# Will this change to a Trainium2 kernel pass its check?

The kernel runs 3 model parts in a row (amd135, samvit, qwen05) on the 8 cores of one Trainium2 chip. It is written with Tile and Bass and kept as a source tree under src/, which a build step joins into one file. The check builds it, runs it in the instruction-level simulator with the race detector on, and compares the outputs with a reference. The source before the change passes.

## The change

~~~diff
--- a/src/amd135/attention.py
+++ b/src/amd135/attention.py
@@ -6,7 +6,7 @@
 from src.common.matmul import accumulate
 from src.common.order import copy_on
 from src.common.routes import PAIR
-BY_ACT = (1, 2, 4, 7, 10)
+BY_ACT = (1, 2, 4, 5, 7, 10)
 BLOCKS = (3, 2, 1, 0)
 SLOTS = (2, 1, 0)
 UNITS = [(j, slot) for j in BLOCKS for slot in SLOTS]
--- a/src/samvit/ffn.py
+++ b/src/samvit/ffn.py
@@ -9,9 +9,9 @@
     def __init__(self, env, talk):
         self.env, self.talk, a = env, talk, env.arena
         self.hT, self.hidT = [a["s.n2.hT"], a["s.other.hT"]], [a[f"s.hid{i}T"] for i in range(2)]
-        self.pre, self.hid = ([a[f"s.{n}{i}"] for i in range(2)] for n in ("pre", "hid"))
+        self.pre, self.hid = ([a[f"s.{n}{i}"] for i in range(count)] for n, count in (("pre", 2), ("hid", 3)))
         self.there, self.back = a["s.there"], a["s.back"]
-        self.ps, self.halves = {}, [0, 0]
+        self.ps, self.sums, self.out = {}, {}, 0
     def do(self, pieces):
         for p in pieces.split():
             getattr(self, p[0])(int(p[1:]))
@@ -33,12 +33,12 @@
         g, pre = ORDER[k][1], self.pre[k % 2]
         bias = self.env.arena["s.b_up"][:, g * HALF : (g + 1) * HALF]
         self.env.dve.tensor_tensor(out=pre[:], in0=self.ps[k][:], in1=bias, op=ALU.add)
-        self.env.act.activation(self.hid[k % 2][:], pre[:], ACT.Gelu_apprx_tanh)
+        self.env.act.activation(self.hid[k % 3][:], pre[:], ACT.Gelu_apprx_tanh)
     def F(self, k):
         who, g = ORDER[k]
         ps = self.env.arena.banks("s.psH", 5, [P, BLOCKS, P], BF16)
         for b in range(BLOCKS):
-            self.env.pe.transpose(ps[:, b, :], self.hid[k % 2][:, b * P : (b + 1) * P], self.env.consts.ident[:])
+            self.env.pe.transpose(ps[:, b, :], self.hid[k % 3][:, b * P : (b + 1) * P], self.env.consts.ident[:])
         self.env.act.copy(self.hidT[who][:, g * BLOCKS : (g + 1) * BLOCKS, :], ps[:])
     def D(self, i):
         env, who = self.env, (OTHER, OWN)[i // 2]
@@ -46,15 +46,18 @@
         ps, hidT = env.arena.banks("s.ps_down", 7 - i // 2, [P, hi - lo], F32), self.hidT[who]
         w = [env.stream.get(f"s.w_down{g}") for g in range(GROUPS)]
         accumulate(env, ps[:], [(hidT[:, c, :], w[c // BLOCKS][:, c % BLOCKS, lo:hi]) for c in range(hidT.shape[1])])
-        self.halves[who] += 1
-        if who == OTHER:
-            env.dve.tensor_copy(out=self.there[:, lo:hi], in_=ps[:])
-            if self.halves[who] == 2:
-                ffn.share(self.talk, "y", self.there[:], self.back[:])
+        self.sums[i] = ps
+        if len(self.sums) == 4:
+            env.stream.free(*(f"s.w_down{g}" for g in range(GROUPS)))
+    def C(self, i):
+        cols = slice(*column_groups(D)[i % 2])
+        if i < 2:
+            self.env.dve.tensor_copy(out=self.there[:, cols], in_=self.sums[i][:])
+            self.out += 1
         else:
-            env.residual.add(ps[:], slice(lo, hi))
-        if sum(self.halves) == 4:
-            env.stream.free(*(f"s.w_down{g}" for g in range(GROUPS)))
+            self.env.residual.add(self.sums[i][:], cols)
+        if i < 2 and self.out == 2:
+            ffn.share(self.talk, "y", self.there[:], self.back[:])
     def end(self, y, cols):
         env = self.env
         env.dve.tensor_tensor(out=y[:, cols], in0=self.back[:, cols], in1=env.arena["x"][:, cols], op=ALU.add)
--- a/src/samvit/plan.py
+++ b/src/samvit/plan.py
@@ -36,7 +36,7 @@
         b("other.hT", (P, CHUNKS, P), BF16, qkv, HIDDEN),
         *(b(f"hid{i}T", (P, FH // P, P), BF16, ffn, DOWN) for i in range(2)),
         *(b(f"pre{i}", (P, 512), F32, ffn, HIDDEN) for i in range(2)),
-        *(b(f"hid{i}", (P, 512), BF16, ffn, HIDDEN) for i in range(2)),
+        *(b(f"hid{i}", (P, 512), BF16, ffn, HIDDEN) for i in range(3)),
         b("there", (P, D), F32, HIDDEN, "q.out"),
         b("back", (P, D), F32, qkv, DOWN),
     ]
--- a/src/schedule.py
+++ b/src/schedule.py
@@ -32,7 +32,7 @@
 from src.samvit.ffn import Ffn
 STAGES = ["setup", *amd_plan.STAGES, *sam_plan.STAGES, *qwen_plan.STAGES]
 LIMIT = 206 * 1024
-FILL = dict(norm="P5", products="A4 F3 A5 F4 D1", turned="F5", scores="D0")
+FILL = dict(norm="A4 P5", products="A5 F3", turn="F4", turned="F5", scores="D1", part1="C1", gather="D0 C0")
 BY_HAND = {ENG.PE, ENG.Activation, ENG.DVE, ENG.SP, ENG.Pool}
 def prepare(env, sbuf, psum):
     bufs = [Buf("x", (P, D), F32, "setup", "q.merge"), *consts.buffers(STAGES[-1]), *root.buffers("setup", STAGES[-1])]
@@ -127,7 +127,7 @@
         env.stream.hold(a["q.all"][:, 0, :].bitcast(BF16))
         handover.store(env, a["a.y"][:], a["a.yall"], env.outs[0])
         for i, (lo, hi) in enumerate(column_groups(SAM_D)):
-            ffn.do(f"D{2 + i}")
+            ffn.do(f"D{2 + i} C{2 + i}")
             ffn.end(a["s.y"], slice(lo, hi))
             handover.rows_to_root(talk, f"y1.{i}", a["s.y"][:, lo:hi], a[f"s.yall{i}"])
         qwen_ffn.run(env)
~~~

## Review

The change moves feed-forward pieces of the SAM part between fill points, adds a third hid buffer and delays PSUM copies. The first question is how src/samvit/ffn.py defines the pieces P, A, F, D and the order ORDER.

~~~text
$ cat -n src/samvit/ffn.py | sed -n '1,75p'
1	from src.common import ffn, norm
2	from src.common.env import ACT, ALU, BF16, F32, P
3	from src.common.ffn import OTHER, OWN
4	from src.common.matmul import HALF, accumulate, column_groups
5	from src.samvit.config import D, EPS, GROUPS
6	ORDER = ((OWN, 0), (OWN, 1), (OTHER, 0), (OTHER, 1), (OTHER, 2), (OWN, 2))
7	BLOCKS = HALF // P
8	class Ffn:
9	    def __init__(self, env, talk):
10	        self.env, self.talk, a = env, talk, env.arena
11	        self.hT, self.hidT = [a["s.n2.hT"], a["s.other.hT"]], [a[f"s.hid{i}T"] for i in range(2)]
12	        self.pre, self.hid = ([a[f"s.{n}{i}"] for i in range(2)] for n in ("pre", "hid"))
13	        self.there, self.back = a["s.there"], a["s.back"]
14	        self.ps, self.halves = {}, [0, 0]
15	    def do(self, pieces):
16	        for p in pieces.split():
17	            getattr(self, p[0])(int(p[1:]))
18	    def norm(self):
19	        env, col = self.env, lambda n: lambda c: self.env.columns["s"].col(n, c)
20	        norm.ln_features(env, "s.n2", env.arena["x"], col("g_m"), col("b_m"), EPS, (4, 5))
21	    def share(self):
22	        env, x = self.env, self.env.arena["x"]
23	        ffn.share(self.talk, "hT", self.hT[OWN][:], self.hT[OTHER][:])
24	        env.pool.tensor_tensor(out=x[:], in0=x[:], in1=env.arena["s.b_down"][:], op=ALU.add)
25	    def P(self, k):
26	        who, g = ORDER[k]
27	        w, ps = self.env.stream.get(f"s.w_up{g}"), self.env.arena.banks("s.psU", 6 + k % 2, [P, HALF], F32)
28	        accumulate(self.env, ps[:], [(self.hT[who][:, c, :], w[:, c, :]) for c in range(w.shape[1])])
29	        self.ps[k] = ps
30	        if k == len(ORDER) - 1:
31	            self.env.stream.free(*(f"s.w_up{i}" for i in range(GROUPS)))
32	    def A(self, k):
33	        g, pre = ORDER[k][1], self.pre[k % 2]
34	        bias = self.env.arena["s.b_up"][:, g * HALF : (g + 1) * HALF]
35	        self.env.dve.tensor_tensor(out=pre[:], in0=self.ps[k][:], in1=bias, op=ALU.add)
36	        self.env.act.activation(self.hid[k % 2][:], pre[:], ACT.Gelu_apprx_tanh)
37	    def F(self, k):
38	        who, g = ORDER[k]
39	        ps = self.env.arena.banks("s.psH", 5, [P, BLOCKS, P], BF16)
40	        for b in range(BLOCKS):
41	            self.env.pe.transpose(ps[:, b, :], self.hid[k % 2][:, b * P : (b + 1) * P], self.env.consts.ident[:])
42	        self.env.act.copy(self.hidT[who][:, g * BLOCKS : (g + 1) * BLOCKS, :], ps[:])
43	    def D(self, i):
44	        env, who = self.env, (OTHER, OWN)[i // 2]
45	        lo, hi = column_groups(D)[i % 2]
46	        ps, hidT = env.arena.banks("s.ps_down", 7 - i // 2, [P, hi - lo], F32), self.hidT[who]
47	        w = [env.stream.get(f"s.w_down{g}") for g in range(GROUPS)]
48	        accumulate(env, ps[:], [(hidT[:, c, :], w[c // BLOCKS][:, c % BLOCKS, lo:hi]) for c in range(hidT.shape[1])])
49	        self.halves[who] += 1
50	        if who == OTHER:
51	            env.dve.tensor_copy(out=self.there[:, lo:hi], in_=ps[:])
52	            if self.halves[who] == 2:
53	                ffn.share(self.talk, "y", self.there[:], self.back[:])
54	        else:
55	            env.residual.add(ps[:], slice(lo, hi))
56	        if sum(self.halves) == 4:
57	            env.stream.free(*(f"s.w_down{g}" for g in range(GROUPS)))
58	    def end(self, y, cols):
59	        env = self.env
60	        env.dve.tensor_tensor(out=y[:, cols], in0=self.back[:, cols], in1=env.arena["x"][:, cols], op=ALU.add)
~~~

D puts i=0 and i=1 in bank 7 and i=2 and i=3 in bank 6 (line 46), and P uses banks 6 and 7 (line 27), F bank 5 (line 39). The question is which fill pieces FILL in src/schedule.py names for each slot.

~~~text
$ cat -n src/schedule.py | sed -n '1,80p'
1	from src import windows
2	from src.amd135 import attention as amd_attention
3	from src.amd135 import ffn as amd_ffn
4	from src.amd135 import merge as amd_merge
5	from src.amd135 import plan as amd_plan
6	from src.amd135 import qkv as amd_qkv
7	from src.amd135 import setup as amd_setup
8	from src.amd135.config import D, LAYERS
9	from src.common import consts, handover, root
10	from src.common.arena import Arena, Buf
11	from src.common.env import BF16, ENG, F32, P
12	from src.common.exchange import Exchange
13	from src.common.flow import Flow
14	from src.common.matmul import column_groups
15	from src.common.residual import Residual
16	from src.common.stream import Stream
17	from src.qwen05 import attention as qwen_attention
18	from src.qwen05 import ffn as qwen_ffn
19	from src.qwen05 import inputs as qwen_inputs
20	from src.qwen05 import merge as qwen_merge
21	from src.qwen05 import output as qwen_output
22	from src.qwen05 import plan as qwen_plan
23	from src.qwen05 import qkv as qwen_qkv
24	from src.qwen05 import setup as qwen_setup
25	from src.samvit import attention as sam_attention
26	from src.samvit import merge as sam_merge
27	from src.samvit import plan as sam_plan
28	from src.samvit import qkv as sam_qkv
29	from src.samvit import setup as sam_setup
30	from src.samvit.config import D as SAM_D
31	from src.samvit.early import Early
32	from src.samvit.ffn import Ffn
33	STAGES = ["setup", *amd_plan.STAGES, *sam_plan.STAGES, *qwen_plan.STAGES]
34	LIMIT = 206 * 1024
35	FILL = dict(norm="P5", products="A4 F3 A5 F4 D1", turned="F5", scores="D0")
36	BY_HAND = {ENG.PE, ENG.Activation, ENG.DVE, ENG.SP, ENG.Pool}
37	def prepare(env, sbuf, psum):
38	    bufs = [Buf("x", (P, D), F32, "setup", "q.merge"), *consts.buffers(STAGES[-1]), *root.buffers("setup", STAGES[-1])]
39	    bufs += [*amd_plan.buffers(), *sam_plan.buffers(), *qwen_plan.buffers()]
40	    env.arena = a = Arena(sbuf, psum, bufs, STAGES, LIMIT)
41	    env.stream = Stream(env, a.top, LIMIT - a.top)
42	    env.exchange = Exchange(env)
43	    env.flow = Flow(env, "flow")
44	def run(env):
45	    a = env.arena
46	    env.consts = consts.Consts(env)
47	    for i in range(2):
48	        env.sp.dma_start(out=a[f"a0.x{i}"][:], in_=env.ins["amd135_x"][i * P : (i + 1) * P, :])
49	    amd_setup.inputs(env)
50	    amd, sam, qwen = windows.plan(env)
51	    env.stream.open(amd[0]["first"][:1])
52	    amd_setup.later_inputs(env)
53	    env.stream.open(amd[0]["first"][1:])
54	    env.consts.parity(env)
55	    amd_qkv.warm(env, 10)
56	    env.columns["a"].turn(5)
57	    env.rank_on_sp = env.sp.partition_id()
58	    amd_setup.own_rows(env)
59	    sam_setup.own_columns(env)
60	    env.residual = Residual(env, a["x"])
61	    env.residual.restart(a["a0.xb"][:])
62	    amd_layer(env, 0, amd[0], a["a1.xb"], first_extras)
63	    amd_layer(env, 1, amd[1], a["a.y"], second_extras)
64	    sam_and_qwen(env, sam, qwen)
65	def first_extras(env, stage):
66	    if stage == "sends":
67	        sam_setup.flips(env)
68	        amd_setup.masks(env)
69	    elif stage == "arrivals":
70	        sam_setup.position_bias(env)
71	        amd_setup.tables(env, "own")
72	        env.residual.settle()
73	    elif stage == "attention":
74	        sam_setup.inputs(env)
75	    elif stage == "hidden":
76	        sam_setup.repeat_rows(env)
77	def second_extras(env, stage):
78	    if stage == "arrivals":
79	        env.columns["s"].turn(5)
80	        env.columns["e"].turn(5)
~~~

The question here is which calls in lines 80 to 150 pass FILL and drive the pieces that FILL leaves out.

~~~text
$ cat -n src/schedule.py | sed -n '80,150p'
80	        env.columns["e"].turn(5)
81	    elif stage == "attention":
82	        qwen_setup.inputs(env)
83	def amd_layer(env, l, window, out, extras):
84	    partner = ("n1T", "nst1") if l else ()
85	    targets = [env.arena[f"a{l}.{n}"] for n in (*partner, "v", "qT", "kT", "mixed", "h1T", "fst1", "back")]
86	    with env.exchange.open(targets, (*(("n", "nst") if l else ()), "k", "v", "q", "mix", "hT", "st", "y")) as talk:
87	        values = amd_qkv.run(env, l, talk, lambda: extras(env, "sends"))
88	        extras(env, "arrivals")
89	        env.stream.hold(values[:, 0, :])
90	        env.stream.open(window["attention"])
91	        extras(env, "attention")
92	        amd_attention.run(env, l, talk)
93	        amd_merge.run(env, l, window["merge"])
94	        amd_ffn.run(env, l, talk, out, window["hidden"], lambda: extras(env, "hidden"))
95	def sam_and_qwen(env, sam, qwen):
96	    a = env.arena
97	    names = ("s.kT1", "s.v1", "s.other.hT", "s.back", "a.yall", "s.yall0", "s.yall1", "e.rows", "e.res", "e.parts", "q.all", "q.parts")
98	    sends = ("k", "v", "hT", "y", "y0", "rows", "res", "eparts", "y1.0", "y1.1", "all", "parts")
99	    with env.exchange.open([a[n] for n in names], sends) as talk:
100	        sam_qkv.run(env, talk, a["a.y"], sam["start"], lambda: qwen_setup.turn_cache(env))
101	        env.stream.hold(a["s.v1"][:, :P])
102	        env.stream.open(sam["attention"])
103	        sam_merge.add_bias(env)
104	        sam_attention.run(env)
105	        handover.rows_to_root(talk, "y0", a["a.y"][:], a["a.yall"])
106	        sam_merge.run(env, sam["merge"])
107	        ffn, early = Ffn(env, talk), Early(env, talk)
108	        early.pick_residual()
109	        ffn.norm()
110	        early.give_rows(a["s.n2.hT"][:])
111	        ffn.share()
112	        early.give_residual()
113	        env.stream.open(sam["early"], thin=True)
114	        ffn.do("P0 A0 P1")
115	        early.up()
116	        ffn.do("F0 A1")
117	        early.down()
118	        ffn.do("P2 F1 A2 P3 F2 A3 P4")
119	        talk.arrive_at_root([handover.rows_at_root(a["a.yall"], "y0")])
120	        early.arrive(qwen_inputs.residual(env))
121	        fill = lambda slot: ffn.do(FILL.get(slot, ""))
122	        first = qwen_qkv.run(env, fill)
123	        env.stream.open(qwen["input"], first)
124	        env.stream.open(qwen["later"])
125	        qwen_attention.run(env, fill)
126	        qwen_merge.run(env, talk, fill)
127	        env.stream.hold(a["q.all"][:, 0, :].bitcast(BF16))
128	        handover.store(env, a["a.y"][:], a["a.yall"], env.outs[0])
129	        for i, (lo, hi) in enumerate(column_groups(SAM_D)):
130	            ffn.do(f"D{2 + i}")
131	            ffn.end(a["s.y"], slice(lo, hi))
132	            handover.rows_to_root(talk, f"y1.{i}", a["s.y"][:, lo:hi], a[f"s.yall{i}"])
133	        qwen_ffn.run(env)
134	        qwen_output.send(env, talk)
135	        talk.arrive_at_root([handover.rows_at_root(a[f"s.yall{i}"], f"y1.{i}") for i in range(2)])
136	        for i, (lo, hi) in enumerate(column_groups(SAM_D)):
137	            handover.store(env, a["s.y"][:, lo:hi], a[f"s.yall{i}"], env.outs[1][:, lo:hi])
138	        qwen_output.run(env, talk)
~~~

Lines 121 to 132 of src/schedule.py show that the fill slots come from src/qwen05 qkv, attention and merge. The question is which slot names the code calls and on which lines.

~~~text
$ grep -rnE fill src
src/qwen05/setup.py:16:    pool.affine_select(out=pick[:], in_=pick[:], compare_op=ALU.not_equal, fill=1.0, base=-1, pattern=[[-2, SEQS]], channel_multiplier=1)
src/qwen05/setup.py:22:        pool.affine_select(out=lo, in_=lo, compare_op=ALU.not_equal, fill=-1.0, base=-(E * h + n), pattern=[[-1, n]], channel_multiplier=1)
src/qwen05/setup.py:23:        pool.affine_select(out=hi, in_=hi, compare_op=ALU.not_equal, fill=1.0, base=-(E * h), pattern=[[-1, n]], channel_multiplier=1)
src/qwen05/merge.py:6:def run(env, talk, fill):
src/qwen05/merge.py:15:    normed(env, "g_m", row[:, :HALF_ROW].bitcast(BF16).rearrange("p (c b) -> p c b", b=MINE), lambda: fill("norm2"))
src/qwen05/merge.py:18:    fill("gather")
src/qwen05/attention.py:7:def run(env, fill):
src/qwen05/attention.py:9:    s, new = _scores(env, fill)
src/qwen05/attention.py:23:        fill(f"part{n}")
src/qwen05/attention.py:28:def _scores(env, fill):
src/qwen05/attention.py:42:            fill("turned")
src/qwen05/attention.py:45:    fill("scores")
src/qwen05/qkv.py:5:def run(env, fill):
src/qwen05/qkv.py:8:    first = normed(env, "g_a", hT[:], lambda: fill("norm"))
src/qwen05/qkv.py:18:    fill("products")
src/qwen05/qkv.py:23:    _turn(env, fill)
src/qwen05/qkv.py:25:def _turn(env, fill):
src/qwen05/qkv.py:31:    fill("turn")
src/samvit/setup.py:31:        pool.affine_select(out=out, in_=out, compare_op=ALU.not_equal, fill=value, base=-31, pattern=[[1, 32]], channel_multiplier=1)
src/schedule.py:121:        fill = lambda slot: ffn.do(FILL.get(slot, ""))
src/schedule.py:122:        first = qwen_qkv.run(env, fill)
src/schedule.py:125:        qwen_attention.run(env, fill)
src/schedule.py:126:        qwen_merge.run(env, talk, fill)
~~~

The question here is where every PSUM bank is requested, so that each bank 5, 6 and 7 user can be set against the later copies of D.

~~~text
$ grep -rnE 'banks\(|def bank|\.bank\b' src
src/qwen05/output.py:18:    ps = a.banks("q.psY", 0, [SEQS, CHUNKS, P], BF16)
src/qwen05/inputs.py:10:    ps = a.banks("q.psN", 1, [P, CHUNKS, MINE], F32)
src/qwen05/setup.py:47:            ps = a.banks("q.psK", 4 + (2 * b + h) % 2, [P, half, P], BF16)
src/qwen05/merge.py:10:    ps = a.banks("q.psO", 0, [P, CHUNKS, MINE], F32)
src/qwen05/attention.py:16:            turned = env.arena.banks("q.psP", 6, [P, BLOCKS // 2, MINE * KV, 32], BF16)
src/qwen05/attention.py:31:    new = a.banks("q.Sn", 4, [P, 1], F32)
src/qwen05/attention.py:38:        s.append(a.banks("q.S", n, [P, PART], F32))
src/qwen05/attention.py:57:    ps = a.banks("q.psPn", 5, [MINE, P], BF16)
src/qwen05/attention.py:67:    o = a.banks("q.O", 5, [P, MINE, G], F32)
src/qwen05/attention.py:80:    ps = a.banks("q.psI", 4, [P, MINE * G], F32)
src/qwen05/ffn.py:11:        ps[n] = a.banks(f"q.ps_{n}", 2 + i, [P, FC, SEQS], F32)
src/qwen05/ffn.py:21:    out = a.banks("q.ps_down", 4, [P, CHUNKS, SEQS], F32)
src/qwen05/qkv.py:10:    ps = a.banks("q.psQ", 2, [P, G + 1, MINE], F32)
src/qwen05/qkv.py:16:    psv = a.banks("q.psV", 3, [MINE, P], F32)
src/qwen05/qkv.py:29:    ps = a.banks("q.psR", 0, [P, G + 1, MINE], F32)
src/samvit/setup.py:41:            ps = a.banks("s.psB", k, [P, 4, P], F32)
src/samvit/merge.py:16:    out = project_banks(env, "s.ps_o", 0, mixT, [env.stream.get("s.w_o")])
src/samvit/early.py:19:        self.psX = env.arena.banks("e.psX", 1, [P, CHUNKS, SEQS], F32)
src/samvit/early.py:34:        ps = env.arena.banks("e.psE", 0, [P, BLOCKS, SEQS], F32)
src/samvit/early.py:48:        ps = env.arena.banks("e.psD", 0, [P, CHUNKS, SEQS], F32)
src/samvit/attention.py:18:        self.s = [[a.banks("s.S", 2 * k + i, [P, 2, P], F32) for i in range(2)] for k in range(2)]
src/samvit/attention.py:19:        self.psP = [a.banks("s.psP", 4 + k, [P, 4, P], BF16) for k in range(2)]
src/samvit/attention.py:20:        self.o = a.banks("s.O", 6, [P, HEADS, E], F32)
src/samvit/ffn.py:27:        w, ps = self.env.stream.get(f"s.w_up{g}"), self.env.arena.banks("s.psU", 6 + k % 2, [P, HALF], F32)
src/samvit/ffn.py:39:        ps = self.env.arena.banks("s.psH", 5, [P, BLOCKS, P], BF16)
src/samvit/ffn.py:46:        ps, hidT = env.arena.banks("s.ps_down", 7 - i // 2, [P, hi - lo], F32), self.hidT[who]
src/samvit/qkv.py:28:    ps = env.arena.banks(f"s.ps_{n}", bank, [P, D], F32)
src/common/transpose.py:4:    ps = env.arena.banks(name, bank, [P, len(blocks), P], BF16)
src/common/arena.py:54:    def banks(self, name, first, shape, dtype):
src/common/columns.py:18:        ps = env.arena.banks(f"{self.pre}.psC", bank, [P, P], BF16)
src/common/ffn.py:11:    for engine, (cols, ps) in zip(("act", "dve"), project_banks(env, f"{pre}.ps_down", banks[OTHER], hidT[OTHER], weights)):
src/common/ffn.py:14:    out = project_banks(env, f"{pre}.ps_down", banks[OWN], hidT[OWN], weights)
src/common/matmul.py:12:def project_banks(env, name, bank, hT, weights):
src/common/matmul.py:15:        ps = env.arena.banks(name, bank + k, [P, hi - lo], F32)
src/common/hidden.py:10:        self.ps = [[a.banks(f"{pre}.psU", b, [P, HALF], F32) for b in pair] for pair in banks]
src/common/hidden.py:11:        self.psH = [a.banks(f"{pre}.psH", b, [P, BLOCKS, P], BF16) for b in folds]
src/amd135/merge.py:14:    out = project_banks(env, pre + "ps_o", 0, mixT, [env.stream.get(pre + "w_o")])
src/amd135/attention.py:21:        self.s = [a.banks(pre + "S", 2 * k, [P, KEYS], F32) for k in range(2)]
src/amd135/attention.py:22:        self.psP = [a.banks(pre + "psP", 4 + k, [P, 8, P], BF16) for k in range(2)]
src/amd135/attention.py:23:        self.o = [a.banks(pre + "O", 6 + k, [P, MINE, E], F32) for k in range(2)]
(43 lines in all)
~~~

The question here is how src/qwen05/attention.py, run at line 125 of src/schedule.py, calls fill and which banks and engines surround each call.

~~~text
$ cat -n src/qwen05/attention.py | sed -n '1,80p'
1	from src.common.activate import ready
2	from src.common.env import ACT, ALU, BF16, F32, P
3	from src.qwen05.config import BLOCKS, E, G, KV, MINE, PAST, SCALE, group, half
4	COMBOS = [(b, k) for b in range(MINE) for k in range(KV)]
5	PART = 512
6	PARTS = PAST // PART
7	def run(env, fill):
8	    st, axis = env.arena["q.st"], env.axis
9	    s, new = _scores(env, fill)
10	    least, sums, inv = st[:, 26:27], st[:, 30:35], st[:, 36:37]
11	    env.dve.tensor_scalar(out=least, in0=st[:, 25:26], scalar1=-SCALE, scalar2=None, op0=ALU.mult)
12	    for n in range(PARTS):
13	        cols = slice(n * PART, (n + 1) * PART)
14	        env.act.activation(env.arena["q.probs"][:, cols], s[n][:], ACT.Exp, scale=SCALE, bias=least, accum_out=sums[:, n : n + 1])
15	        if n % 2 == 0:
16	            turned = env.arena.banks("q.psP", 6, [P, BLOCKS // 2, MINE * KV, 32], BF16)
17	        _turn(env, n, turned)
18	        if n == 0:
19	            env.act.activation(sums[:, 4:5], new[:], ACT.Exp, scale=SCALE, bias=least)
20	            _new_token(env, sums[:, 4:5])
21	        if n % 2:
22	            _leave(env, n // 2, turned)
23	        fill(f"part{n}")
24	    env.dve.reduce_sum(out=st[:, 35:36], in_=sums, axis=axis.X)
25	    env.dve.reciprocal(out=inv, in_=st[:, 35:36])
26	    env.dve.tensor_scalar(out=env.arena["q.invE"][:], in0=env.arena["q.places"][:], scalar1=inv, scalar2=None, op0=ALU.mult)
27	    _mix(env)
28	def _scores(env, fill):
29	    a, st, axis = env.arena, env.arena["q.st"], env.axis
30	    qT, kT, kn = a["q.qT"], a["q.kT"], a["q.kn"]
31	    new = a.banks("q.Sn", 4, [P, 1], F32)
32	    for b, k in COMBOS:
33	        env.pe.matmul(new[group(b, k), :], qT[half(k), b, :], kn[half(k), b : b + 1], start=True, stop=True)
34	    top, s = st[:, 20:25], []
35	    env.dve.tensor_copy(out=top[:, 4:5], in_=new[:])
36	    for n in range(PARTS):
37	        cols = slice(n * PART, (n + 1) * PART)
38	        s.append(a.banks("q.S", n, [P, PART], F32))
39	        for b, k in COMBOS:
40	            env.pe.matmul(s[n][group(b, k), :], qT[half(k), b, :], kT[half(k), b, cols], start=True, stop=True)
41	        if n == 0:
42	            fill("turned")
43	        env.dve.reduce_max(out=top[:, n : n + 1], in_=s[n][:], axis=axis.X)
44	    ready(env, ACT.Exp)
45	    fill("scores")
46	    env.dve.reduce_max(out=st[:, 25:26], in_=top, axis=axis.X)
47	    return s, new
48	def _turn(env, n, turned):
49	    per = PART // P
50	    for i in range(per):
51	        block = n * per + i
52	        out = turned[:, block % (BLOCKS // 2)].rearrange("p c g -> p (c g)")
53	        env.pe.transpose(out, env.arena["q.probs"][:, block * P : (block + 1) * P], env.consts.ident[:])
54	def _new_token(env, p):
55	    a = env.arena
56	    env.dve.tensor_scalar(out=a["q.pn"][:], in0=a["q.mine"][:], scalar1=p, scalar2=None, op0=ALU.mult)
57	    ps = a.banks("q.psPn", 5, [MINE, P], BF16)
58	    env.pe.transpose(ps[:], a["q.pn"][:], env.consts.ident[:])
59	    env.dve.tensor_copy(out=a["q.pnT"][:], in_=ps[:])
60	def _leave(env, h, turned):
61	    blocks = slice(h * BLOCKS // 2, (h + 1) * BLOCKS // 2)
62	    env.dve.tensor_copy(out=env.arena["q.pT"][:, blocks], in_=turned[:, :, :, :G])
63	def _mix(env):
64	    a, v = env.arena, env.stream.get("q.v")
65	    pT, vn = a["q.pT"], a["q.vn"]
66	    rows = a["q.pnT"][:].rearrange("t (b k g) -> t k b g", b=MINE, k=KV)
67	    o = a.banks("q.O", 5, [P, MINE, G], F32)
68	    for k in range(KV):
69	        env.pe.matmul(o[half(k)], vn[:, half(k)], rows[:, k, :, :G], start=True, stop=False, skip_group_check=True)
70	    for n in range(BLOCKS):
71	        for b, k in COMBOS:
72	            last = n == BLOCKS - 1
73	            env.pe.matmul(o[half(k), b, :], v[:, b, k, n * E : (n + 1) * E], pT[:, n, KV * b + k, :], start=False, stop=last, skip_group_check=True)
74	        if n == BLOCKS // 2:
75	            _spread(env)
76	    inv = a["q.invF"][:].rearrange("p (b g) -> p b g", b=MINE)
77	    env.dve.tensor_tensor(out=a["q.mixT"][:], in0=o[:], in1=inv, op=ALU.mult)
78	def _spread(env):
79	    a = env.arena
80	    ps = a.banks("q.psI", 4, [P, MINE * G], F32)
~~~

The question here is how src/qwen05/merge.py, run at line 126 of src/schedule.py, calls fill and which banks and exchanges surround each call.

~~~text
$ cat -n src/qwen05/merge.py | sed -n '1,80p'
1	from src.common.activate import ready
2	from src.common.env import ACT, ALU, BF16, F32, P
3	from src.common.matmul import accumulate
4	from src.qwen05.config import CHUNKS, G, HALF_ROW, MINE
5	from src.qwen05.inputs import normed, residual
6	def run(env, talk, fill):
7	    a = env.arena
8	    x, row, mixT = residual(env), a["q.row"], a["q.mixT"]
9	    w = env.stream.get("q.w_o")
10	    ps = a.banks("q.psO", 0, [P, CHUNKS, MINE], F32)
11	    for m in range(CHUNKS):
12	        accumulate(env, ps[:, m, :], [(w[:, g, m * P : (m + 1) * P], mixT[:, :, g]) for g in range(G)])
13	    env.stream.free("q.w_o")
14	    env.dve.tensor_tensor(out=x, in0=ps[:], in1=x, op=ALU.add)
15	    normed(env, "g_m", row[:, :HALF_ROW].bitcast(BF16).rearrange("p (c b) -> p c b", b=MINE), lambda: fill("norm2"))
16	    ready(env, ACT.Silu)
17	    talk.gather("all", a["q.all"][:], row[:], "R p f -> S p R f")
18	    fill("gather")
~~~

The slots run in the order norm, products, turn, turned, scores, part1, gather, so D1 and D0 share bank 7 with C1 between them, and share y moves behind gather all. Hazards: bank 7 release, hid lifetimes, there lifetime, send order, BY_ACT. Which stages bound the SAM buffers in src/samvit/plan.py?

~~~text
$ cat -n src/samvit/plan.py | sed -n '1,70p'
1	from src.common import columns
2	from src.common.arena import Buf
3	from src.common.env import BF16, CORES, F32, P
4	from src.common.matmul import column_groups
5	from src.samvit.config import CHUNKS, D, FH, HEADS
6	STAGES = ["s.qkv", "s.attn", "s.merge", "s.ffn"]
7	LOADED, TURNED = "a0.attn", "a1.qkv"
8	HIDDEN, DOWN = "q.attn", "q.merge"
9	def buffers():
10	    b = lambda n, shape, dtype, first, last=None: Buf("s." + n, shape, dtype, first, last or first)
11	    qkv, attn, merge, ffn = STAGES
12	    return [
13	        *columns.buffers("s", LOADED, TURNED, ffn),
14	        *columns.buffers("eb", "a0.qkv", TURNED, ffn),
15	        *_early(),
16	        b("b_rows", (1, 5 * D + FH), BF16, LOADED, "a0.ffn"),
17	        *(b(f"b_{n}", (P, D), BF16, "a0.ffn", last) for n, last in (("q", qkv), ("k", qkv), ("v", qkv), ("o", merge), ("down", ffn))),
18	        b("b_up", (P, FH), BF16, "a0.ffn", HIDDEN),
19	        b("table", (32, HEADS, 480), BF16, "setup", "a0.qkv"),
20	        b("flips", (32, 4, 32), BF16, "a0.qkv"),
21	        b("bias", (P, HEADS, 2, P), BF16, "a0.qkv", attn),
22	        b("y", (P, D), BF16, DOWN, "q.out"),
23	        *(b(f"yall{i}", (P, CORES - 1, hi - lo), BF16, qkv, "q.out") for i, (lo, hi) in enumerate(column_groups(D))),
24	        b("mixed", (P, D), BF16, attn, merge),
25	        b("mixT", (P, CHUNKS, P), BF16, merge),
26	        b("ast", (P, 64), F32, attn),
27	        b("qT", (P, CHUNKS, P), BF16, qkv, attn),
28	        *(b(f"{n}.sb", (P, D), BF16, qkv) for n in "qk"),
29	        *(b(f"kT{i}", (P, CHUNKS, P), BF16, qkv, ("q.out", attn)[i]) for i in range(2)),
30	        *(b(f"v{i}", (P, D), BF16, qkv, ("q.out", attn)[i]) for i in range(2)),
31	        *(b(f"low{i}", (P, 2, 256), F32, attn) for i in range(3)),
32	        b("seen", (P, 1), BF16, attn),
33	        *(b(f"probs{i}", (P, 2, 256), BF16, attn) for i in range(2)),
34	        *(b(f"pT{i}", (P, 4, P), BF16, attn) for i in range(2)),
35	        *(x for n, s in (("n1", qkv), ("n2", ffn)) for x in (b(n + ".xn", (P, D), BF16, s), b(n + ".hT", (P, CHUNKS, P), BF16, s, "q.out" if n == "n2" else s), b(n + ".stats", (P, 16), F32, s))),
36	        b("other.hT", (P, CHUNKS, P), BF16, qkv, HIDDEN),
37	        *(b(f"hid{i}T", (P, FH // P, P), BF16, ffn, DOWN) for i in range(2)),
38	        *(b(f"pre{i}", (P, 512), F32, ffn, HIDDEN) for i in range(2)),
39	        *(b(f"hid{i}", (P, 512), BF16, ffn, HIDDEN) for i in range(2)),
40	        b("there", (P, D), F32, HIDDEN, "q.out"),
41	        b("back", (P, D), F32, qkv, DOWN),
42	    ]
43	def _early():
44	    b = lambda n, shape, dtype, first="s.ffn", last="q.in": Buf("e." + n, shape, dtype, first, last)
45	    return [
46	        b("h", (P, CHUNKS, 16), BF16, last="q.out"),
47	        b("rows", (P, CHUNKS, 16), BF16, "s.qkv"),
48	        b("xs", (P, CORES, CHUNKS, 2), F32, last="q.out"),
49	        b("res", (P, CHUNKS, 2), F32, "s.qkv"),
50	        b("pre", (P, 3, 16), F32),
51	        b("hid", (P, 3, 16), BF16),
52	        b("part", (P, CORES, CHUNKS, 2), F32, last="q.out"),
53	        b("parts", (P, CORES, CHUNKS, 2), F32, "s.qkv"),
54	        b("y", (P, CHUNKS, 2), BF16, "q.in"),
55	    ]
~~~

src/samvit/plan.py bounds there to q.attn up to q.out and hid to s.ffn up to q.attn. The question here is how src/common/arena.py places buffers by stage and how banks, at line 54, makes a PSUM tile.

~~~text
$ cat -n src/common/arena.py | sed -n '1,80p'
1	from dataclasses import dataclass
2	from src.common.env import BANK, BF16
3	ALIGN, BURST = 32, 256
4	SMALL = 1536
5	def aligned(n, size):
6	    a = BURST if size >= BURST else ALIGN
7	    return -(-n // a) * a
8	@dataclass(frozen=True)
9	class Buf:
10	    name: str
11	    shape: tuple
12	    dtype: object
13	    first: str
14	    last: str
15	    @property
16	    def bytes(self):
17	        n = 2 if self.dtype == BF16 else 4
18	        for d in self.shape[1:]:
19	            n *= d
20	        return aligned(n, n)
21	def place(bufs, stages):
22	    at = {s: i for i, s in enumerate(stages)}
23	    end = lambda b: at[b.last] + (b.bytes <= SMALL)
24	    done, offsets = [], {}
25	    for b in sorted(bufs, key=lambda b: -b.bytes):
26	        lo, hi = at[b.first], end(b)
27	        assert lo <= hi, b
28	        alive = sorted((offsets[o.name], o.bytes) for o in done if at[o.first] <= hi and lo <= end(o))
29	        start = 0
30	        for o, size in alive:
31	            if start + b.bytes <= o:
32	                break
33	            start = max(start, aligned(o + size, b.bytes))
34	        assert b.name not in offsets, b.name
35	        offsets[b.name] = start
36	        done.append(b)
37	    return offsets, aligned(max(offsets[b.name] + b.bytes for b in bufs), BURST)
38	class Arena:
39	    def __init__(self, sbuf, psum, bufs, stages, limit):
40	        self.sbuf, self.psum = sbuf, psum
41	        self.bufs = {b.name: b for b in bufs}
42	        self.offsets, self.top = place(bufs, stages)
43	        self.limit = limit
44	        self.tiles = {}
45	        self.count = 0
46	    def __getitem__(self, name):
47	        if name not in self.tiles:
48	            b = self.bufs[name]
49	            self.tiles[name] = self.sbuf.tile(list(b.shape), b.dtype, name=name.replace(".", "_"), offset=self.offsets[name])
50	        return self.tiles[name]
51	    def at(self, name, shape, dtype, offset):
52	        assert offset >= self.top, (name, offset, self.top)
53	        return self.sbuf.tile(list(shape), dtype, name=name.replace(".", "_"), offset=offset)
54	    def banks(self, name, first, shape, dtype):
55	        self.count += 1
56	        return self.psum.tile(list(shape), dtype, name=f"{name.replace('.', '_')}_{self.count}", offset=first * BANK)
~~~

Arena placement sorts by bytes, so a 1024-byte hid2 (512 BF16 columns) can shift only equal or smaller buffers; arena.py line 23 keeps small buffers one stage more. The question here is how src/common/exchange.py orders sends, semaphores and arrivals, since share y moves from before gather all to after it.

~~~text
$ cat -n src/common/exchange.py | sed -n '1,80p'
1	from contextlib import contextmanager
2	from concourse import bass
3	from src.common.env import CORES
4	from src.common.routes import PAIR, arms, engines
5	GROUP = [list(range(CORES))]
6	PORT = 4
7	TARGETS = 4
8	def transfers(rank, to, lanes, dst, src, end):
9	    out, rows = [], src.shape[0] // len(lanes)
10	    assert rows % PORT == 0, (src.shape, lanes)
11	    for i, e in enumerate(lanes):
12	        pieces = []
13	        for k in range(rows // PORT):
14	            first = rows * i + PORT * ((k + rank + to) % (rows // PORT))
15	            group = slice(first, first + PORT)
16	            pieces.append(([bass.Src(src[group])], [end(dst[group])]))
17	        out.append(bass.RemoteDMATransfer(dma_engine_mask=1 << e, pieces=pieces))
18	    return out
19	class Talk:
20	    def __init__(self, env, cc, names):
21	        self.env, self.cc = env, cc
22	        self.arrive = dict(zip(names, cc.sems))
23	        self.local, self.spread = cc.sems[len(names) :]
24	        self.sent = []
25	    def send(self, name, moves, width=PAIR, last=False):
26	        self.sent.append((moves, abs(width)))
27	        for rank, places in arms(self.env):
28	            out = [self._transfers(name, rank, to, places[to], width, dst, src) for to, dst, src in moves(rank)]
29	            for k in range(0, len(out), TARGETS):
30	                self.cc.remote_dma_fused([t for ts in out[k : k + TARGETS] for t in ts], local_sem=self.local)
31	            if last:
32	                self._wait_for_reads(rank)
33	    def arrive_at_root(self, waits, last=False):
34	        for rank, _ in arms(self.env):
35	            if last:
36	                self._wait_for_reads(rank)
37	            for name, count, acquire in waits if rank == 0 else []:
38	                self.wait(name, count, acquire)
39	    def _wait_for_reads(self, rank):
40	        done = [(width, src) for moves, width in self.sent for _, _, src in moves(rank)]
41	        if done:
42	            self.cc.wait_inc(self.local, sum(w for w, _ in done), acquire_for_writing=[s for _, s in done], block_collective=True)
43	    def _transfers(self, name, rank, to, at, width, dst, src):
44	        end = lambda ap: bass.Dst(ap, rid=at.rid, pnc=at.pnc, write_sem=self.arrive[name].sem)
45	        return transfers(rank, to, engines(rank, to, width), dst, src, end)
46	    def gather(self, name, dst, src, pattern):
47	        cc = self.cc
48	        n = cc.remote_dma_broadcast_einops(dst, src, remote_sem=self.arrive[name], repeat=pattern, local_sem=self.spread)
49	        cc.wait_inc(self.spread, self.env.pool.remote_dma_broadcast_local_sem_inc, acquire_for_writing=[src], block_collective=True)
50	        self.wait(name, n, [dst])
51	    def wait(self, name, n, acquire):
52	        self.cc.wait_inc(self.arrive[name], n, acquire=acquire)
53	class Exchange:
54	    def __init__(self, env):
55	        self.env = env
56	    @contextmanager
57	    def open(self, outs, names):
58	        args = dict(replica_groups=GROUP, sems=len(names) + 2, shared_outs=[o[:] for o in outs], alternate_barrier_sems=True)
59	        with self.env.tc.collective(**args) as cc:
60	            yield Talk(self.env, cc, names)
~~~

The question here is what BY_ACT decides in src/amd135/attention.py, since unit 5 moves to the Activation engine.

~~~text
$ cat -n src/amd135/attention.py | sed -n '1,80p'
1	from src.amd135.config import E, KEYS, MINE, SCALE, heads, key_blocks, query, rows
2	from src.common import softmax
3	from src.common.activate import ready
4	from src.common.chain import Chain
5	from src.common.env import ACT, BF16, CORES, F32, P
6	from src.common.matmul import accumulate
7	from src.common.order import copy_on
8	from src.common.routes import PAIR
9	BY_ACT = (1, 2, 4, 7, 10)
10	BLOCKS = (3, 2, 1, 0)
11	SLOTS = (2, 1, 0)
12	UNITS = [(j, slot) for j in BLOCKS for slot in SLOTS]
13	TURNS = {"score": 2, "lower": 3, "rise": 2, "turn": 2, "leave": 2}
14	class Causal(Chain):
15	    def __init__(self, env, l):
16	        super().__init__(env, len(UNITS), TURNS)
17	        a, pre = env.arena, f"a{l}."
18	        self.kT, self.v, self.qT, self.st = (a[pre + n] for n in ("kT", "v", "qT", "ast"))
19	        some = lambda n, count: [a[f"{pre}{n}{i}"] for i in range(count)]
20	        self.low, self.probs, self.pT, self.out = some("low", 3), some("probs", 2), some("pT", 2), some("mix", 4)
21	        self.s = [a.banks(pre + "S", 2 * k, [P, KEYS], F32) for k in range(2)]
22	        self.psP = [a.banks(pre + "psP", 4 + k, [P, 8, P], BF16) for k in range(2)]
23	        self.o = [a.banks(pre + "O", 6 + k, [P, MINE, E], F32) for k in range(2)]
24	        self.mask, self.finished = a["a.mask"], {}
25	    def keys(self, u):
26	        return key_blocks(*UNITS[u]) * P
27	    def col(self, u, k):
28	        j, i = UNITS[u]
29	        c = 16 * j + 4 * k + i
30	        return self.st[:, c : c + 1]
31	    def leaver(self, u):
32	        return "act" if u in BY_ACT else "dve"
33	    def _products(self, u):
34	        j, slot = UNITS[u]
35	        part, n, out = rows(slot), key_blocks(j, slot), []
36	        for b in range(0, n, 4):
37	            e = min(b + 4, n)
38	            args = (self.s[u % 2][:, b * P : e * P], self.qT[part, query(j, slot), :], self.kT[part, b:e, :])
39	            out.append(lambda args=args: self.env.pe.matmul(*args, start=True, stop=True))
40	        return out
41	    def score(self, u):
42	        return [m() for m in self._products(u)][-1]
43	    def score_pair(self, u):
44	        self.flow.wait("pe", *(self.marks["lower"][w - 2] for w in (u, u + 1) if w >= 2))
45	        steps = [m for pair in zip(self._products(u), self._products(u + 1)) for m in pair]
46	        last = [m() for m in steps][-1]
47	        self.marks["score"][u] = self.marks["score"][u + 1] = ("pe", self.flow.mark("pe", last))
48	    def lower(self, u):
49	        n = self.keys(u)
50	        mask = self.mask[:, int(UNITS[u][1] == 1), KEYS - n :]
51	        return softmax.masked_low(self.env, self.s[u % 2][:, :n], mask, self.low[u % 3][:, :n], self.col(u, 0), SCALE)
52	    def rise(self, u):
53	        n = self.keys(u)
54	        return softmax.exponentials(self.env, self.low[u % 3][:, :n], self.col(u, 0), self.probs[u % 2][:, :n], self.col(u, 1))
55	    def turn(self, u):
56	        for b in range(key_blocks(*UNITS[u])):
57	            m = self.env.pe.transpose(self.psP[u % 2][:, b, :], self.probs[u % 2][:, b * P : (b + 1) * P], self.env.consts.ident[:])
58	        return m
59	    def leave(self, u):
60	        n = key_blocks(*UNITS[u])
61	        return copy_on(self.env, self.leaver(u), self.pT[u % 2][:, :n, :], self.psP[u % 2][:, :n, :])
62	    def mix(self, u):
63	        j, slot = UNITS[u]
64	        pairs = [(self.pT[u % 2][:, b, :], self.v[:, b, rows(slot)]) for b in range(key_blocks(j, slot))]
65	        return accumulate(self.env, self.o[j % 2][:, slot, :], pairs, last=True)
66	    def go_mix(self, u):
67	        j, slot = UNITS[u]
68	        self.go("mix", u, *([self.finished[j + 2]] if slot == SLOTS[0] and j + 2 in self.finished else []))
69	    def finish(self, j):
70	        st, last = self.st[:, 16 * j : 16 * j + 16], UNITS.index((j, SLOTS[-1]))
71	        self.flow.wait("dve", self.marks["mix"][last], self.marks["rise"][last])
72	        self.flow.follow("dve", self.env.dve.reciprocal(out=st[:, 8:11], in_=st[:, 4:7]))
73	        inv = st[:, 8 : 8 + MINE].unsqueeze(2).broadcast_to([P, MINE, E])
74	        m = softmax.scale_heads(self.env, self.out[j][:], self.o[j % 2][:], inv)
75	        self.finished[j] = ("dve", self.flow.mark("dve", m))
76	    def order(self):
77	        self.score_pair(0)
78	        self.go("lower", 0), self.go("lower", 1)
79	        self.go("score", 2)
80	        self.go("lower", 2)
~~~

UNITS has 12 units and leaver sends unit 5 to act under the change. The question here is which waits go in src/common/chain.py adds for leave, and whether they depend on the engine that BY_ACT picks.

~~~text
$ cat -n src/common/chain.py | sed -n '1,80p'
1	class Chain:
2	    ENGINE = {"score": "pe", "lower": "dve", "rise": "act", "turn": "pe", "mix": "pe"}
3	    READS = {"lower": "score", "rise": "lower", "turn": "rise", "leave": "turn", "mix": "leave"}
4	    FREED = {"score": "lower", "lower": "rise", "rise": "turn", "turn": "leave", "leave": "mix"}
5	    def __init__(self, env, units, turns):
6	        self.env, self.flow, self.units, self.turns = env, env.flow, units, turns
7	        self.marks = {s: {} for s in (*self.ENGINE, "leave")}
8	    def engine(self, stage, u):
9	        return self.ENGINE.get(stage) or self.leaver(u)
10	    def leaver(self, u):
11	        raise NotImplementedError
12	    def go(self, stage, u, *more):
13	        if not 0 <= u < self.units:
14	            return
15	        e, need = self.engine(stage, u), list(more)
16	        if stage in self.READS:
17	            need.append(self.marks[self.READS[stage]][u])
18	        if stage in self.FREED and u >= self.turns[stage]:
19	            need.append(self.marks[self.FREED[stage]][u - self.turns[stage]])
20	        self.flow.wait(e, *need)
21	        self.marks[stage][u] = (e, self.flow.mark(e, getattr(self, stage)(u)))
22	    def section(self, name, order, tiles):
23	        done = {}
24	        with self.env.tc.tile_critical(name=name, done=done):
25	            self.flow.begin()
26	            order()
27	            for (engine, count), some in tiles():
28	                done.setdefault((self.flow.sems[engine], count), []).extend(t[:] for t in some)
~~~

Lines 12 to 21 of chain.py make a leave wait by mark on the turn of its unit and, from unit 2 on, on the mix of two units before, whether act or dve runs it. Whether the libraries set a rule on unfinished sends was not read and stays open. The question is whether the changed kernel passes.

## Verdict

1. The change moves A, F and D pieces between slots, splits the C pieces off D, adds hid2, copies D sums later, sends y after gather all, and gives attention unit 5 to act.
2. hid: A5 now precedes F3. With k % 3, A3 and F3 use hid0, A4 hid1, A5 and F5 hid2; F2 has read hid2 before (schedule.py line 118). A5 reuses pre1 after A3's activation.
3. Bank 7: P5's sum is read by A5 before D1; D1 at scores, C1 at part1, then D0, C0. The qwen05 attention and merge lines use banks 0 to 6. D2, C2, D3, C3 alternate in bank 6 after q.psP left by _leave.
4. Placement: arena.py sorts by size, so the 1024-byte hid2 can move only equal or smaller buffers placed later. It likely lands on bytes of buffers dead by s.ffn and leaves the top and ring alone; there first lives at C1, inside q.attn. Not every buffer was checked.
5. Unit 5: by chain.py leave 5 waits on turn 5 and mix 3, and mix 5 and turn 7 wait on leave 5, by engine mark, so act is ordered.
6. y has its own arrival semaphore; gather needs nothing of y, and w_down is freed after D3 as before.
7. The heaviest risk is the order of y after gather: whether the libraries set a rule on unfinished sends was not read and stays open. The total sent is unchanged, so it likely passes.

Forecast: passes.

## The check

~~~text
tile_stack_amd135_samvit_qwen05.py: 51 modules, 1956 lines
Relative error of output 0 in the simulator: 6.340e-03
Relative error of output 1 in the simulator: 7.968e-03
Relative error of output 2 in the simulator: 8.552e-03
1 passed
~~~

## What the pass rests on

The changed kernel passed with errors of 6.340e-03, 7.968e-03 and 8.552e-03. FILL puts A5 before F3 in products, so the third hid buffer takes the activation of piece 5 and leaves that of piece 3 in hid0. What does the check report when the third entry of self.hid is made hid0?

The third hid buffer keeps the activation of piece 3 alive until F3, because FILL issues A5 before F3. With the third entry pointing at hid0, A5 writes the Gelu of piece 5 over that of piece 3. F3 is issued after A5, so it should transpose piece 5 into columns of the OTHER hidden tile. The partner core then receives a wrong y, and output 1 should differ from the reference without a race or a deadlock.

~~~diff
--- a/src/samvit/ffn.py
+++ b/src/samvit/ffn.py
@@ -9,7 +9,7 @@
     def __init__(self, env, talk):
         self.env, self.talk, a = env, talk, env.arena
         self.hT, self.hidT = [a["s.n2.hT"], a["s.other.hT"]], [a[f"s.hid{i}T"] for i in range(2)]
-        self.pre, self.hid = ([a[f"s.{n}{i}"] for i in range(count)] for n, count in (("pre", 2), ("hid", 3)))
+        self.pre, self.hid = ([a[f"s.{n}{i % 2}"] for i in range(count)] for n, count in (("pre", 2), ("hid", 3)))
         self.there, self.back = a["s.there"], a["s.back"]
         self.ps, self.sums, self.out = {}, {}, 0
     def do(self, pieces):
~~~

The build and the run should complete without a race or a deadlock. The comparison should fail with wrong values in output 1, at a relative error far above 7.968e-03, while outputs 0 and 2 should keep their errors.

~~~text
tile_stack_amd135_samvit_qwen05.py: 51 modules, 1956 lines
Relative error of output 0 in the simulator: 6.340e-03
Relative error of output 1 in the simulator: 1.947e-01
Relative error of output 2 in the simulator: 8.552e-03
E   AssertionError: relative error 1.946524e-01 > 2e-2 in output 1
E   assert 0.194652384698941 < 0.02
1 failed
~~~

## Why

In src/samvit/ffn.py, A(k) writes a hid buffer and F(k) transposes it. FILL in src/schedule.py now issues A5 before F3 in the slot products. With k % 3, A3 and F3 use s.hid0 and A5 uses s.hid2, so A5 leaves piece 3 intact, and the check passed. With the third entry of self.hid pointed at s.hid0, output 1 failed at 1.947e-01 against a limit of 2e-2, while outputs 0 and 2 kept their errors. The runs do not isolate the D1, C1, D0, C0 order in bank 7, share y after gather all, or the leave of attention unit 5 on act.

In these runs, the values held where each F(k) was issued before the next A that writes the same hid buffer, and failed where A5 overwrote s.hid0 before F3.

Read before the verdict: src/samvit/ffn.py:1-75, src/schedule.py:1-80, src/schedule.py:80-150, src/qwen05/attention.py:1-80, src/qwen05/merge.py:1-80, src/samvit/plan.py:1-70, src/common/arena.py:1-80, src/common/exchange.py:1-80, src/amd135/attention.py:1-80, src/common/chain.py:1-80.
